# Will this change to a Trainium2 kernel pass its check?

The kernel runs 3 model parts in a row (unet, mamba780, pythia1b) on the 8 cores of one Trainium2 chip. It is written with Tile and Bass and kept as a source tree under src/, which a build step joins into one file. The check builds it, runs it in the instruction-level simulator with the race detector on, and compares the outputs with a reference. The source before the change passes.

## The change

~~~diff
--- a/src/common/consts.py
+++ b/src/common/consts.py
@@ -5,10 +5,8 @@
     ("identf", "const", 256, (128, 128), F32),
     ("ones", "const", 768, (128, 128), BF),
     ("onesf", "const", 1024, (128, 8), F32),
-    ("gaa", "act", 36224, (128, 128), F32),
-    ("gab", "act", 36736, (128, 128), F32),
-    ("gba", "act", 37248, (128, 128), F32),
-    ("gbb", "act", 37760, (128, 128), F32),
+    ("ga", "act", 36224, (128, 128), F32),
+    ("gb", "act", 36736, (128, 128), F32),
     ("qsel", "const", 1056, (128, 32), BF),
     ("negmask", "const", 1376, (128, 128), BF),
     ("sel", "const", 1632, (96, 6, 128), BF),
@@ -24,9 +22,8 @@
     ("dtrow", "const", 4960, (3, 96), BF),
     ("dtc", "const", 5152, (96, 5), F32),
     ("dtap", "const", 5184, (128, 5, 4, 128), BF),
-    ("vrow_b", "const", 10304, (10, 4, 32), BF),
-    ("rsel", "act", 38272, (10, 2, 512), BF),
-    ("gind", "act", 33184, (4, 2, 128), F32),
+    ("rsel", "act", 37248, (10, 3, 512), BF),
+    ("gind", "act", 33184, (4, 128), F32),
     ("mhalf", "const", 10624, (128, 1), F32),
     ("skipv", "const", 10656, (128, 3), F32),
     ("headsel", "act", 33184, (6, 3, 128), F32),
@@ -48,13 +45,11 @@
     g.memset(s.onesf[:], 1.0)
     g.memset(s.mhalf[:], -0.5)
     g.memset(s.gind[:], 0.0)
-    g.affine_select(out=s.gind[:, 0, 0:120].rearrange("g (a b) -> g a b", a=3), in_=s.gind[:, 0, 0:120].rearrange("g (a b) -> g a b", a=3),
-                    compare_op=OP.not_equal, fill=1.0, base=0, pattern=[[-1, 3], [0, 40]], channel_multiplier=1)
-    g.affine_select(out=s.gind[:, 0, 120:128], in_=s.gind[:, 0, 120:128], compare_op=OP.not_equal, fill=1.0, base=-3, pattern=[[0, 8]], channel_multiplier=1)
-    g.affine_select(out=s.gind[:, 1, :], in_=s.gind[:, 1, :], compare_op=OP.not_equal, fill=1.0, base=-3, pattern=[[0, 128]], channel_multiplier=1)
-    for n, (dst, src, to, part) in enumerate(((s.gaa, 0, 0, 40.0), (s.gab, 0, 1, 40.0), (s.gba, 1, 0, 160.0), (s.gbb, 1, 1, 160.0))):
-        nc.tensor.matmul(k.bank(7, 128, 128, 128 * n), lhsT=s.gind[:, src, :], rhs=s.gind[:, to, :], start=True, stop=True)
-        nc.vector.tensor_scalar(dst[:], k.bank(7, 128, 128, 128 * n), 1.0 / part, None, OP.mult)
+    by_group = s.gind[:].rearrange("g (a b c) -> g a b c", a=4, b=4)
+    g.affine_select(out=by_group, in_=by_group, compare_op=OP.not_equal, fill=1.0, base=0, pattern=[[0, 4], [-1, 4], [0, 8]], channel_multiplier=1)
+    nc.tensor.matmul(k.bank(7, 128, 128), lhsT=s.gind[:], rhs=s.gind[:], start=True, stop=True)
+    nc.vector.tensor_scalar(s.ga[:], k.bank(7, 128, 128), 1.0 / 40, None, OP.mult)
+    nc.vector.tensor_scalar(s.gb[:], k.bank(7, 128, 128), 1.0 / 160, None, OP.mult)
     g.memset(s.qsel[:], 0.0)
     for quarter in range(4):
         diagonal(nc, s.qsel[:], 32, 1.0, 32 * quarter)
@@ -97,9 +92,8 @@
         r = ROWS[name][0]
         for half in range(2):
             q.dma_start(out=s.vrow[r : r + 1, 32 * half : 32 * half + 32], in_=i["pythia1b_" + name][:, :])
-    for r in range(8):
-        q.dma_start(out=s.gam[16 * r : 16 * r + 16, 0:10], in_=i["mamba780_g_a"][160 * r : 160 * r + 160].rearrange("(c p) -> p c", p=16), allow_slow_non_contiguous=True)
-    q.dma_start(out=s.gam[:, 10:12], in_=i["mamba780_g_a"][1280:1536].rearrange("(c p) -> p c", p=128), allow_slow_non_contiguous=True)
+    q.dma_start(out=s.gam[:, 0:10], in_=i["mamba780_g_a"][0:1280].rearrange("(p c) -> p c", c=10))
+    q.dma_start(out=s.gam[:, 10:12], in_=i["mamba780_g_a"][1280:1536].rearrange("(p c) -> p c", c=2))
     nc.gpsimd.memset(s.dtrow[:], 0.0)
     for part in range(3):
         q.dma_start(out=s.dtrow[0:1, 32 * part : 32 * part + 6], in_=i["mamba780_dt_bias"][:].unsqueeze(0))
@@ -109,11 +103,10 @@
     q.dma_start(out=s.hsel[:], in_=table[k.own_row(), :].broadcast_to([128, 2]))
 def turn_vectors(k):
     nc, s = k.nc, k.s
-    nc.vector.tensor_copy(s.vrow_b[:], s.vrow_u[:, 128:160].unsqueeze(1).broadcast_to([10, 4, 32]))
-    for n, rows in enumerate((s.vrow_u[:, 0:128], s.vrow_b[:].rearrange("r g m -> r (g m)"))):
-        nc.tensor.matmul(k.bank(7, 128, 10, 16 * n), lhsT=rows, rhs=s.ident[0:10, 0:10], start=True, stop=True)
+    for n in range(2):
+        for q in range(4):
+            nc.tensor.matmul(k.bank(7, 128, 10, 16 * n)[32 * q : 32 * q + 32], lhsT=s.vrow_u[:, 4 if n else q : 160 : 5], rhs=s.ident[0:10, 0:10], start=True, stop=True)
         nc.vector.tensor_copy(s.uvec[:, :, n], k.bank(7, 128, 10, 16 * n))
-    nc.vector.memset(s.vrow_b[:, 1:4, :], 0.0)
     nc.tensor.matmul(k.bank(7, 128, 109, 64), lhsT=s.vrow[:], rhs=s.ident[0:109, 0:109], start=True, stop=True)
     nc.vector.tensor_copy(s.vv[:], k.bank(7, 128, 109, 64))
     nc.vector.memset(s.vv[64:128, ROWS["cos"][0] : ROWS["cos"][0] + 1], 1.0)
--- a/src/common/exchange.py
+++ b/src/common/exchange.py
@@ -13,10 +13,9 @@
     with opened(k, [m[0] for m in moves], len(moves)) as cc:
         for n, move in enumerate(moves):
             send(cc, n, [move])
-ROWS = "R (c p) f -> S (R p) c f"
+ROWS = "R (p c) f -> S (R p) c f"
 def send_channels(cc, pieces, a, b, cols):
-    for n in range(4):
-        send(cc, n, [(pieces[n][:, :, 0:cols], a[32 * n : 32 * n + 32, 0:cols], ROWS, dict(c=2, p=16))])
-    quarters = range(cols // 128)
-    send(cc, 4, [(pieces[4][:, :, 128 * g : 128 * g + 128], b[32 * g : 32 * g + 32], ROWS, dict(c=2, p=16)) for g in quarters])
+    for r in range(4):
+        send(cc, r, [(pieces[r][:, :, 0:cols], a[32 * r : 32 * r + 32, 0:cols], ROWS, dict(c=2, p=16))])
+    send(cc, 4, [(pieces[4][:, :, 128 * g : 128 * g + 128], b[32 * g : 32 * g + 32], ROWS, dict(c=2, p=16)) for g in range(cols // 128)])
 
--- a/src/common/groupnorm.py
+++ b/src/common/groupnorm.py
@@ -1,5 +1,5 @@
 from src.common.types import OP
-from src.unet.config import BIAS, EPS, MG, MSQ, MV, RSTD, SCALE, ST, VAR
+from src.unet.config import BIAS, EPS, MEAN, MG, MV, RSTD, SCALE, ST, VAR
 def scale_and_bias(k, first, second, vg, vb, pe, dve, pool):
     nc, n = k.nc, k.s.nrm
     v, t = nc.vector, nc.tensor
@@ -11,27 +11,25 @@
         v.bn_aggr(mv[:, 0:2], st).then_inc(k.dve, 1)
         v.wait_ge(k.dve, dve + 3 * i + 2)
         v.scalar_tensor_tensor(mv[:, 2:3], mv[:, 0:1], mv[:, 0:1], mv[:, 1:2], OP.mult, OP.add).then_inc(k.dve, 1)
-    mva, mvb = n[:, MV : MV + 3 : 2], n[:, MV + 3 : MV + 6 : 2]
     t.wait_ge(k.dve, dve + 6)
-    for at, from_a, from_b in ((0, k.s.gaa, k.s.gba), (2, k.s.gab, k.s.gbb)):
-        t.matmul(k.bank(7, 128, 2, at), lhsT=from_b[:], rhs=mvb, start=True, stop=False)
-        last = t.matmul(k.bank(7, 128, 2, at), lhsT=from_a[:], rhs=mva, start=False, stop=True)
-    last.then_inc(k.pe, 1)
-    mean, square = k.bank(7, 128, 4)[:, 0:4:2], k.bank(7, 128, 4)[:, 1:4:2]
+    t.matmul(k.bank(7, 128, 2), lhsT=k.s.gb[:], rhs=n[:, MV + 3 : MV + 6 : 2], start=True, stop=False)
+    t.matmul(k.bank(7, 128, 2), lhsT=k.s.ga[:], rhs=n[:, MV : MV + 3 : 2], start=False, stop=True).then_inc(k.pe, 1)
+    mean, square = k.bank(7, 128, 1), k.bank(7, 128, 1, 1)
     g, b = k.s.uvec[:, vg, :], k.s.uvec[:, vb, :]
     v.wait_ge(k.pe, pe + 1)
-    v.tensor_copy(n[:, MSQ : MSQ + 2], mean).then_inc(k.dve, 1)
+    v.tensor_copy(n[:, MEAN : MEAN + 1], mean).then_inc(k.dve, 1)
     v.wait_ge(k.dve, dve + 7)
-    v.tensor_tensor(n[:, VAR : VAR + 2], n[:, MSQ : MSQ + 2], mean, OP.mult).then_inc(k.dve, 1)
+    v.scalar_tensor_tensor(n[:, VAR : VAR + 1], n[:, MEAN : MEAN + 1], n[:, MEAN : MEAN + 1], square, OP.mult, OP.subtract, reverse1=True).then_inc(k.dve, 1)
     v.wait_ge(k.dve, dve + 8)
-    v.scalar_tensor_tensor(n[:, VAR : VAR + 2], square, EPS, n[:, VAR : VAR + 2], OP.add, OP.subtract).then_inc(k.dve, 1)
-    v.tensor_tensor(n[:, MG : MG + 2], n[:, MSQ : MSQ + 2], g, OP.mult).then_inc(k.dve, 1)
+    v.tensor_scalar(n[:, VAR : VAR + 1], n[:, VAR : VAR + 1], EPS, None, OP.add).then_inc(k.dve, 1)
+    v.tensor_scalar(n[:, MG : MG + 2], g, n[:, MEAN : MEAN + 1], None, OP.mult).then_inc(k.dve, 1)
     nc.gpsimd.wait_ge(k.dve, dve + 9)
-    nc.gpsimd.tensor_tensor(n[:, RSTD : RSTD + 2], n[:, VAR : VAR + 2], k.s.mhalf[:].broadcast_to([128, 2]), OP.pow).then_inc(k.pool, 1)
+    nc.gpsimd.tensor_tensor(n[:, RSTD : RSTD + 1], n[:, VAR : VAR + 1], k.s.mhalf[:], OP.pow).then_inc(k.pool, 1)
     v.wait_ge(k.dve, dve + 10)
     v.wait_ge(k.pool, pool + 1)
-    v.tensor_tensor(n[:, SCALE : SCALE + 2], n[:, RSTD : RSTD + 2], g, OP.mult)
+    rstd = n[:, RSTD : RSTD + 1]
+    v.tensor_scalar(n[:, SCALE : SCALE + 2], g, rstd, None, OP.mult)
     for tile in range(2):
-        v.scalar_tensor_tensor(n[:, BIAS + tile : BIAS + tile + 1], n[:, MG + tile : MG + tile + 1], n[:, RSTD + tile : RSTD + tile + 1], b[:, tile : tile + 1],
+        v.scalar_tensor_tensor(n[:, BIAS + tile : BIAS + tile + 1], n[:, MG + tile : MG + tile + 1], rstd, b[:, tile : tile + 1],
                                OP.mult, OP.subtract, reverse1=True).then_inc(k.dve, 1)
 
--- a/src/loads.py
+++ b/src/loads.py
@@ -1,24 +1,20 @@
-def by_core(w, cut, src):
-    for r in range(8):
-        yield w[16 * r : 16 * r + 16, 0:10, cut], src[160 * r : 160 * r + 160].rearrange("(c p) n -> p c n", p=16)
 def unet(k):
     s, i = k.s, k.i
     for w, name in ((s.wc1, "w_c1"), (s.wc2, "w_c2")):
-        for r in range(8):
-            for j in range(3):
-                yield w[16 * r : 16 * r + 16, j], i["unet_" + name][j, 160 * r : 160 * r + 160].rearrange("(c p) n -> p c n", p=16)
+        for j in (1, 0, 2):
+            yield w[:, j], i["unet_" + name][j].rearrange("(p c) n -> p c n", c=10)
     for n, own, sh in (("q", 0, 256), ("k", 128, 320), ("v", 384, 512)):
         src = i["unet_w_" + n]
-        yield from by_core(s.wqkv, slice(own, own + 128), k.own(src[:, :], 128))
-        yield from by_core(s.wqkv, slice(sh, sh + 64), k.shared(src[:, :]))
+        yield s.wqkv[:, :, own : own + 128], k.own(src[:, :], 128).rearrange("(p c) n -> p c n", c=10)
+        yield s.wqkv[:, :, sh : sh + 64], k.shared(src[:, :]).rearrange("(p c) n -> p c n", c=10)
     src = i["unet_w_o"]
     yield s.wo[:], src[0:1024, :].rearrange("(r p) n -> p r n", p=128)
     yield s.wos[:], src[1024:1280, :].rearrange("(i p) n -> p i n", p=64)
 def mamba(k):
     s, i = k.s, k.i
     for w, src in ((s.wdt, i["mamba780_w_dt"][:, :]), (s.wu, k.own(i["mamba780_w_u"][:, :], 384)), (s.wbc, i["mamba780_w_u"][:, 3072:3328]), (s.wz, i["mamba780_w_z"][:, :])):
-        yield from by_core(w, slice(None), src)
-        yield w[:, 10:12, :], src[1280:1536].rearrange("(c p) n -> p c n", p=128)
+        yield w[:, 0:10, :], src[0:1280].rearrange("(p c) n -> p c n", c=10)
+        yield w[:, 10:12, :], src[1280:1536].rearrange("(p c) n -> p c n", c=2)
     yield s.wmo[:], i["mamba780_w_o"][:, :].rearrange("(c p) n -> p c n", p=128)
 def pythia(k):
     s, i = k.s, k.i
--- a/src/mamba/intake.py
+++ b/src/mamba/intake.py
@@ -9,13 +9,13 @@
     with exchange.opened(k, [*(p[:] for p in out), rows], 6) as cc:
         exchange.send_channels(cc, out, s.y0a, s.y0b, T)
         exchange.send(cc, 5, [(rows, s.y0tok[:], "R p a c -> S p a (R c)", None)])
-    for q in range(16):
-        r, c = q // 10, q % 10
-        nc.sync.dma_start(out=s.xe[16 * (q % 8) : 16 * (q % 8) + 16, q // 8, :], in_=out[c // 2][16 * r : 16 * r + 16, c % 2, :])
+    for c in range(10):
+        n = 26 if c < 6 else 25
+        nc.sync.dma_start(out=s.xe[c // 2 : 5 * (n - 1) + c // 2 + 1 : 5, c % 2, :], in_=out[c % 5][0:n, c // 5, :])
     nc.sync.dma_start(out=k.y0d[:, 1280:1536], in_=k.y0d[:, 0:256])
     nc.sync.dma_start(out=k.o[0][:, :], in_=k.y0d[:, 0:1280])
 def chunk(s, c):
-    return getattr(s, f"xf{c // 2}")[:, c % 2, :] if c < 10 else s.xe[:, c - 10, :]
+    return getattr(s, f"xf{c % 5}")[:, c // 5, :] if c < 10 else s.xe[:, c - 10, :]
 def scale(k):
     nc, s = k.nc, k.s
     for c in range(CHUNKS):
--- a/src/unet/config.py
+++ b/src/unet/config.py
@@ -4,5 +4,5 @@
 EPS = 1e-6
 VEC = dict(g_r1=0, b_r1=1, b_c1c=2, time=3, g_r2=4, b_r2=5, b_c2c=6, g_at=7, b_at=8, b_o=9)
 Q_OWN, K_OWN, Q_SH, V_OWN = 0, 128, 256, 384
-ST, MV, MSQ, VAR, RSTD, MG, SCALE, BIAS = 0, 12, 18, 20, 22, 24, 26, 28
+ST, MV, MEAN, VAR, RSTD, MG, SCALE, BIAS = 0, 12, 18, 20, 22, 24, 26, 28
 
--- a/src/unet/conv.py
+++ b/src/unet/conv.py
@@ -5,32 +5,31 @@
 from src.unet.intake import pieces, silu
 ORDER = (1, 0, 2)
 def taps(k, w, h):
-    for i, piece in enumerate(h):
+    for r, piece in enumerate(h):
         for tile in (1, 0):
             for n in range(2 * TAPS):
-                c, j = 2 * i + n // TAPS, ORDER[n % TAPS]
+                c, j = n // TAPS, ORDER[n % TAPS]
                 lo, hi = max(0, 1 - j), T - max(0, j - 1)
-                step = 6 * i + n
-                g = step % 4
-                out = k.bank(2)[32 * g : 32 * g + 32] if tile else k.bank(0)
-                m = k.nc.tensor.matmul(out[:, lo:hi], lhsT=w[:, j, c, 128:160] if tile else w[:, j, c, 0:128], rhs=piece[:, n // TAPS, lo + j - 1 : hi + j - 1],
-                                       start=False, stop=step >= (26 if tile else 29))
-            if i == 4:
+                for q in range(4) if tile == 0 else ((6 * r + n) % 4,):
+                    m = k.nc.tensor.matmul(k.bank(2 * tile)[32 * q : 32 * q + 32, lo:hi], lhsT=w[:, j, 5 * c + r, 4 if tile else q : 160 : 5],
+                                           rhs=piece[:, c, lo + j - 1 : hi + j - 1], start=False, stop=6 * r + n >= (26 if tile else 29))
+            if r == 4:
                 m.then_inc(k.pe, 1)
 def conv(k, which, w, src, dst, vg, vb):
     nc, s, n = k.nc, k.s, k.s.nrm
     t = nc.tensor
     h, out = pieces(k, src), pieces(k, dst)
     with exchange.opened(k, [p[:] for p in out], 5) as cc:
-        used = [s.nrm[:], s.uvec[:], s.gaa[:], s.gab[:], s.gba[:], s.gbb[:], s.mhalf[:], *k.whole(0, 2, 7)]
-        done = {(k.pe, 4): [w[:], *(p[:] for p in h), s.qsel[:], s.vrow_u[:], s.vrow_b[:], s.rsel[:], s.pb[:], *([s.ident[:], s.x0a[:], s.x0b[:]] if which else [])],
+        used = [s.nrm[:], s.uvec[:], s.ga[:], s.gb[:], s.mhalf[:], *k.whole(0, 2, 7)]
+        done = {(k.pe, 4): [w[:], *(p[:] for p in h), s.qsel[:], s.vrow_u[:], s.rsel[:], s.pb[:], *([s.ident[:], s.x0a[:], s.x0b[:]] if which else [])],
                 (k.dve, 12 + 2 * which): used, (k.pool, 1): used, (k.act, 3): used}
         done[(k.dve, 14) if which else (k.act, 3)] = [s.hla[:], s.hlb[:], *used]
         if which:
             done[(k.act, 3)] = [s.x1a[:], s.x1b[:], s.pb[:], *used]
         with k.tc.tile_critical(name=f"unet_conv{which}", done=done):
-            t.matmul(k.bank(0), lhsT=s.vrow_u[:, 0:128], rhs=s.rsel[:, which, :], start=True, stop=False)
-            t.matmul(k.bank(2), lhsT=s.vrow_b[:].rearrange("r g m -> r (g m)"), rhs=s.rsel[:, which, :], start=True, stop=False)
+            for q in range(4):
+                t.matmul(k.bank(0)[32 * q : 32 * q + 32], lhsT=s.vrow_u[:, q:160:5], rhs=s.rsel[:, which, :], start=True, stop=False)
+                t.matmul(k.bank(2)[32 * q : 32 * q + 32], lhsT=s.vrow_u[:, 4:160:5], rhs=s.rsel[:, 2 if q else which, :], start=True, stop=False)
             if which:
                 t.matmul(k.bank(0), lhsT=s.ident[:], rhs=s.x0a[:], start=False, stop=False)
                 t.matmul(k.bank(1, 128, 128), lhsT=s.ident[:], rhs=s.x0b[:], start=True, stop=False)
--- a/src/unet/intake.py
+++ b/src/unet/intake.py
@@ -13,14 +13,15 @@
     nc, s = k.nc, k.s
     out = pieces(k, "a")
     with exchange.opened(k, [p[:] for p in out], 5) as cc:
-        used = [s.nrm[:], s.uvec[:], s.gaa[:], s.gab[:], s.gba[:], s.gbb[:], s.mhalf[:], *k.whole(0, 7)]
+        used = [s.nrm[:], s.uvec[:], s.ga[:], s.gb[:], s.mhalf[:], *k.whole(0, 7)]
         done = {(k.pe, 3): [s.xt[:], s.ident[:]], (k.act, 3): [s.x0a[:], s.x0b[:], s.hla[:]], (k.act, 4): [s.hlb[:], *used], (k.dve, 12): used, (k.pool, 1): used}
         with k.tc.tile_critical(name="unet_intake", done=done):
             for g in range(4):
-                last = nc.tensor.matmul(k.bank(1, 128, 128)[32 * g : 32 * g + 32], lhsT=s.xt[:, g, 128:160], rhs=s.ident[:], start=True, stop=True)
+                last = nc.tensor.matmul(k.bank(1, 128, 128)[32 * g : 32 * g + 32], lhsT=s.xt[:, g, 4:160:5], rhs=s.ident[:], start=True, stop=True)
             last.then_inc(k.pe, 1)
             for g in range(4):
-                last = nc.tensor.matmul(k.bank(0, 128, 128, 128 * g), lhsT=s.xt[:, g, 0:128], rhs=s.ident[:], start=True, stop=True)
+                for r in range(4):
+                    last = nc.tensor.matmul(k.bank(0, 128, 128, 128 * g)[32 * r : 32 * r + 32], lhsT=s.xt[:, g, r:160:5], rhs=s.ident[:], start=True, stop=True)
             last.then_inc(k.pe, 1)
             nc.scalar.wait_ge(k.dve, 1)
             nc.scalar.copy(s.x0b[:], k.bank(1, 128, 128)).then_inc(k.act, 1)
--- a/src/unet/proj.py
+++ b/src/unet/proj.py
@@ -6,9 +6,10 @@
     chunks = [(s.wo[:, r, :], s.mixo_all[:, r, :]) for r in range(8)]
     chunks += [(s.wos[:, i, :], s.mixs_all[:].rearrange("p r f -> p (r f)")[:, i * T : i * T + T]) for i in range(4)]
     for n, (w, x) in enumerate(chunks):
-        t.matmul(k.bank(2)[32 * (n % 4) : 32 * (n % 4) + 32], lhsT=w[:, 128:160], rhs=x, start=n < 4, stop=n >= 8)
+        t.matmul(k.bank(2)[32 * (n % 4) : 32 * (n % 4) + 32], lhsT=w[:, 4:160:5], rhs=x, start=n < 4, stop=n >= 8)
     for n, (w, x) in enumerate(chunks):
-        t.matmul(k.bank(0), lhsT=w[:, 0:128], rhs=x, start=n == 0, stop=n == 11)
+        for q in range(4):
+            t.matmul(k.bank(0)[32 * q : 32 * q + 32], lhsT=w[:, q:160:5], rhs=x, start=n == 0, stop=n == 11)
     nc.scalar.copy(s.pb[:], k.bank(2))
     for g in range(4):
         t.matmul(k.bank(1, 128, 128)[32 * g : 32 * g + 32], lhsT=s.qsel[:], rhs=s.pb[:, 128 * g : 128 * g + 128], start=True, stop=True)
@@ -16,7 +17,9 @@
         nc.vector.scalar_tensor_tensor(y[:], ps, s.uvec[:, VEC["b_o"], tile : tile + 1], x1[:], OP.add, OP.add)
     for g in range(4):
         t.matmul(k.bank(4, 128, 128, g * 128), lhsT=s.y0a[:, g * 128 : g * 128 + 128], rhs=s.ident[:], start=True, stop=True)
-    nc.scalar.copy(s.y0tok[:, :, 0:128], k.bank(4).rearrange("p (g m) -> p g m", g=4))
+    tok = s.y0tok[:].rearrange("p g (m r) -> p g r m", r=5)
+    for g in range(4):
+        nc.scalar.copy(tok[:, g, 0:4, :], k.bank(4, 128, 128, g * 128).rearrange("p (r m) -> p r m", r=4))
     t.matmul(k.bank(5, 128, 128), lhsT=s.y0b[:], rhs=s.ident[:], start=True, stop=True)
-    nc.scalar.copy(s.y0tok[:, :, 128:160], k.bank(5, 128, 128).rearrange("p (g m) -> p g m", g=4))
+    nc.scalar.copy(tok[:, :, 4, :], k.bank(5, 128, 128).rearrange("p (g m) -> p g m", g=4))
 
--- a/src/unet/qkv.py
+++ b/src/unet/qkv.py
@@ -11,7 +11,7 @@
     x = pieces(k, "a")
     for b, at in ((0, Q_OWN), (1, K_OWN), (2, Q_SH)):
         for c in range(CHUNKS):
-            nc.tensor.matmul(k.bank(b), lhsT=s.wqkv[:, c, at : at + 128], rhs=x[c // 2][:, c % 2, :], start=c == 0, stop=c == CHUNKS - 1)
+            nc.tensor.matmul(k.bank(b), lhsT=s.wqkv[:, c, at : at + 128], rhs=x[c % 5][:, c // 5, :], start=c == 0, stop=c == CHUNKS - 1)
     for h in range(2):
         rows = slice(64 * h, 64 * h + 64)
         v.tensor_scalar(s.qh[0:64, h, :], k.bank(0)[rows], col(s, "bq_own")[rows], None, OP.add)
@@ -25,7 +25,7 @@
     for tt in range(4):
         b = 3 + tt % 2
         for c in range(CHUNKS):
-            nc.tensor.matmul(k.bank(b, 128, 192), lhsT=x[c // 2][:, c % 2, tt * 128 : tt * 128 + 128], rhs=s.wqkv[:, c, V_OWN : V_OWN + 192],
+            nc.tensor.matmul(k.bank(b, 128, 192), lhsT=x[c % 5][:, c // 5, tt * 128 : tt * 128 + 128], rhs=s.wqkv[:, c, V_OWN : V_OWN + 192],
                              start=c == 0, stop=c == CHUNKS - 1)
         nc.scalar.copy(s.vaug[:, tt, :, 0:64], k.bank(b, 128, 192).rearrange("p (h e) -> p h e", h=3))
 
~~~

## Review

The change sets the channel order of the U-Net so that a partition p holds the ten consecutive channels 10p to 10p+9. Which files does src/ hold, so that each reader and writer of the renamed or reshaped tiles can be found?

~~~text
$ wc -l src/*
    1 src/NAME
  206 src/build.py
   33 src/common/arena.py
  130 src/common/consts.py
   21 src/common/exchange.py
   36 src/common/groupnorm.py
   21 src/common/kit.py
    3 src/common/stream.py
    8 src/common/types.py
   30 src/loads.py
   27 src/main.py
    9 src/mamba/config.py
   27 src/mamba/intake.py
   17 src/mamba/output.py
   36 src/mamba/plan.py
   53 src/mamba/project.py
   38 src/mamba/ssd.py
   28 src/pythia/attention.py
   12 src/pythia/cache.py
    8 src/pythia/config.py
   33 src/pythia/intake.py
   30 src/pythia/mlp.py
   43 src/pythia/plan.py
   19 src/pythia/qkv.py
   34 src/schedule.py
   33 src/unet/attention.py
    7 src/unet/config.py
   58 src/unet/conv.py
   31 src/unet/intake.py
   36 src/unet/plan.py
   21 src/unet/proj.py
   30 src/unet/qkv.py
 1119 total
~~~

src holds 32 files. In src/common/consts.py the change puts ga and gb in place of gaa to gbb, moves and enlarges rsel, reshapes gind where it lies and drops vrow_b. Which tiles lie at the act and const offsets touched?

~~~text
$ cat -n src/common/consts.py | sed -n '1,80p'
1	import numpy as np
2	from src.common.types import BF, F32, OP
3	TENSORS = [
4	    ("ident", "const", 0, (128, 128), BF),
5	    ("identf", "const", 256, (128, 128), F32),
6	    ("ones", "const", 768, (128, 128), BF),
7	    ("onesf", "const", 1024, (128, 8), F32),
8	    ("gaa", "act", 36224, (128, 128), F32),
9	    ("gab", "act", 36736, (128, 128), F32),
10	    ("gba", "act", 37248, (128, 128), F32),
11	    ("gbb", "act", 37760, (128, 128), F32),
12	    ("qsel", "const", 1056, (128, 32), BF),
13	    ("negmask", "const", 1376, (128, 128), BF),
14	    ("sel", "const", 1632, (96, 6, 128), BF),
15	    ("nsel", "const", 3168, (96, 6), BF),
16	    ("pswap", "const", 3200, (128, 128), F32),
17	    ("vrow_u", "const", 3712, (10, 160), BF),
18	    ("uvec", "const", 4032, (128, 10, 2), F32),
19	    ("vrow", "const", 4128, (109, 128), BF),
20	    ("vv", "const", 4384, (128, 109), F32),
21	    ("gam", "const", 4832, (128, 12), BF),
22	    ("gamf", "const", 4864, (128, 12), F32),
23	    ("hsel", "const", 4928, (128, 2), F32),
24	    ("dtrow", "const", 4960, (3, 96), BF),
25	    ("dtc", "const", 5152, (96, 5), F32),
26	    ("dtap", "const", 5184, (128, 5, 4, 128), BF),
27	    ("vrow_b", "const", 10304, (10, 4, 32), BF),
28	    ("rsel", "act", 38272, (10, 2, 512), BF),
29	    ("gind", "act", 33184, (4, 2, 128), F32),
30	    ("mhalf", "const", 10624, (128, 1), F32),
31	    ("skipv", "const", 10656, (128, 3), F32),
32	    ("headsel", "act", 33184, (6, 3, 128), F32),
33	]
34	NEG = -(2.0**100)
35	ROWS = dict(g_a=(0, 16), b_a=(16, 16), g_m=(32, 16), b_m=(48, 16), b_q=(64, 2), b_k=(66, 2), b_v=(68, 2), b_up=(70, 8),
36	            taps=(78, 20), g_o=(98, 3), bq_own=(101, 1), bk_own=(102, 1), bv_own=(103, 1), bq_sh=(104, 1), bk_sh=(105, 1),
37	            bv_sh=(106, 1), cos=(107, 1), sin=(108, 1))
38	def diagonal(nc, t, shape, fill, shift=0):
39	    nc.gpsimd.affine_select(out=t, in_=t, compare_op=OP.not_equal, fill=fill, base=-shift, pattern=[[-1, shape]], channel_multiplier=1)
40	def build(k):
41	    nc, s = k.nc, k.s
42	    g = nc.gpsimd
43	    g.memset(s.ident[:], 0.0)
44	    diagonal(nc, s.ident[:], 128, 1.0)
45	    g.memset(s.identf[:], 0.0)
46	    diagonal(nc, s.identf[:], 128, 1.0)
47	    g.memset(s.ones[:], 1.0)
48	    g.memset(s.onesf[:], 1.0)
49	    g.memset(s.mhalf[:], -0.5)
50	    g.memset(s.gind[:], 0.0)
51	    g.affine_select(out=s.gind[:, 0, 0:120].rearrange("g (a b) -> g a b", a=3), in_=s.gind[:, 0, 0:120].rearrange("g (a b) -> g a b", a=3),
52	                    compare_op=OP.not_equal, fill=1.0, base=0, pattern=[[-1, 3], [0, 40]], channel_multiplier=1)
53	    g.affine_select(out=s.gind[:, 0, 120:128], in_=s.gind[:, 0, 120:128], compare_op=OP.not_equal, fill=1.0, base=-3, pattern=[[0, 8]], channel_multiplier=1)
54	    g.affine_select(out=s.gind[:, 1, :], in_=s.gind[:, 1, :], compare_op=OP.not_equal, fill=1.0, base=-3, pattern=[[0, 128]], channel_multiplier=1)
55	    for n, (dst, src, to, part) in enumerate(((s.gaa, 0, 0, 40.0), (s.gab, 0, 1, 40.0), (s.gba, 1, 0, 160.0), (s.gbb, 1, 1, 160.0))):
56	        nc.tensor.matmul(k.bank(7, 128, 128, 128 * n), lhsT=s.gind[:, src, :], rhs=s.gind[:, to, :], start=True, stop=True)
57	        nc.vector.tensor_scalar(dst[:], k.bank(7, 128, 128, 128 * n), 1.0 / part, None, OP.mult)
58	    g.memset(s.qsel[:], 0.0)
59	    for quarter in range(4):
60	        diagonal(nc, s.qsel[:], 32, 1.0, 32 * quarter)
61	    g.memset(s.rsel[:], 0.0)
62	    for n, row in ((0, 2), (0, 3), (1, 6)):
63	        g.affine_select(out=s.rsel[:, n, :], in_=s.rsel[:, n, :], compare_op=OP.not_equal, fill=1.0, base=-row, pattern=[[0, 512]], channel_multiplier=1)
64	    g.memset(s.negmask[:], 0.0)
65	    g.affine_select(out=s.negmask[:], in_=s.negmask[:], compare_op=OP.is_ge, fill=NEG, base=0, pattern=[[1, 128]], channel_multiplier=-1)
66	    g.memset(s.sel[:], 0.0)
67	    g.memset(s.nsel[:], 0.0)
68	    for part in range(3):
69	        g.affine_select(out=s.sel[:], in_=s.sel[:], compare_op=OP.not_equal, fill=1.0, base=-32 * part, pattern=[[-1, 6], [0, 128]], channel_multiplier=1)
70	        g.affine_select(out=s.nsel[:], in_=s.nsel[:], compare_op=OP.not_equal, fill=-1.0, base=-32 * part, pattern=[[-1, 6]], channel_multiplier=1)
71	    g.memset(s.pswap[:], 0.0)
72	    diagonal(nc, s.pswap[:, 0:32], 32, -1.0, 32)
73	    diagonal(nc, s.pswap[:, 32:64], 32, 1.0, 0)
74	def load_vectors(k):
75	    nc, s, i = k.nc, k.s, k.i
76	    q = nc.sync
77	    for row, name in enumerate(("g_r1", "b_r1", "b_c1c", "time", "g_r2", "b_r2", "b_c2c", "g_at", "b_at", "b_o")):
78	        src = i["unet_" + name]
79	        q.dma_start(out=s.vrow_u[row : row + 1, :], in_=src[:, :] if name == "time" else src[:].unsqueeze(0))
80	    nc.gpsimd.memset(s.vrow[:], 0.0)
~~~

src/common/consts.py shows gaa to gbb at act 36224 to 38272 and rsel behind them to 40320. The hazards are shared bytes at act 37248, strided stationary operands, counts in groupnorm, partial-bank accumulation and channel order in the exchange. How does conv place its waits and increments?

~~~text
$ cat -n src/unet/conv.py | sed -n '1,58p'
1	from src.common import exchange
2	from src.common.groupnorm import scale_and_bias
3	from src.common.types import FN, OP
4	from src.unet.config import BIAS, SCALE, T, TAPS, VEC
5	from src.unet.intake import pieces, silu
6	ORDER = (1, 0, 2)
7	def taps(k, w, h):
8	    for i, piece in enumerate(h):
9	        for tile in (1, 0):
10	            for n in range(2 * TAPS):
11	                c, j = 2 * i + n // TAPS, ORDER[n % TAPS]
12	                lo, hi = max(0, 1 - j), T - max(0, j - 1)
13	                step = 6 * i + n
14	                g = step % 4
15	                out = k.bank(2)[32 * g : 32 * g + 32] if tile else k.bank(0)
16	                m = k.nc.tensor.matmul(out[:, lo:hi], lhsT=w[:, j, c, 128:160] if tile else w[:, j, c, 0:128], rhs=piece[:, n // TAPS, lo + j - 1 : hi + j - 1],
17	                                       start=False, stop=step >= (26 if tile else 29))
18	            if i == 4:
19	                m.then_inc(k.pe, 1)
20	def conv(k, which, w, src, dst, vg, vb):
21	    nc, s, n = k.nc, k.s, k.s.nrm
22	    t = nc.tensor
23	    h, out = pieces(k, src), pieces(k, dst)
24	    with exchange.opened(k, [p[:] for p in out], 5) as cc:
25	        used = [s.nrm[:], s.uvec[:], s.gaa[:], s.gab[:], s.gba[:], s.gbb[:], s.mhalf[:], *k.whole(0, 2, 7)]
26	        done = {(k.pe, 4): [w[:], *(p[:] for p in h), s.qsel[:], s.vrow_u[:], s.vrow_b[:], s.rsel[:], s.pb[:], *([s.ident[:], s.x0a[:], s.x0b[:]] if which else [])],
27	                (k.dve, 12 + 2 * which): used, (k.pool, 1): used, (k.act, 3): used}
28	        done[(k.dve, 14) if which else (k.act, 3)] = [s.hla[:], s.hlb[:], *used]
29	        if which:
30	            done[(k.act, 3)] = [s.x1a[:], s.x1b[:], s.pb[:], *used]
31	        with k.tc.tile_critical(name=f"unet_conv{which}", done=done):
32	            t.matmul(k.bank(0), lhsT=s.vrow_u[:, 0:128], rhs=s.rsel[:, which, :], start=True, stop=False)
33	            t.matmul(k.bank(2), lhsT=s.vrow_b[:].rearrange("r g m -> r (g m)"), rhs=s.rsel[:, which, :], start=True, stop=False)
34	            if which:
35	                t.matmul(k.bank(0), lhsT=s.ident[:], rhs=s.x0a[:], start=False, stop=False)
36	                t.matmul(k.bank(1, 128, 128), lhsT=s.ident[:], rhs=s.x0b[:], start=True, stop=False)
37	            taps(k, w, h)
38	            nc.scalar.wait_ge(k.pe, 1)
39	            nc.scalar.copy(s.pb[:], k.bank(2)).then_inc(k.act, 1)
40	            t.wait_ge(k.act, 1)
41	            for g in range(4):
42	                last = t.matmul(k.bank(1, 128, 128)[32 * g : 32 * g + 32], lhsT=s.qsel[:], rhs=s.pb[:, 128 * g : 128 * g + 128], start=not which, stop=True)
43	            last.then_inc(k.pe, 1)
44	            scale_and_bias(k, (0, k.bank(0), 2), (1, k.bank(1, 128, 128), 3), vg, vb, pe=3, dve=0, pool=0)
45	            if which:
46	                for tile, (hl, x1, ps) in enumerate(((s.hla, s.x1a, k.bank(0)), (s.hlb, s.x1b, k.bank(1, 128, 128)))):
47	                    nc.vector.wait_ge(k.act, 2 + tile)
48	                    nc.vector.wait_ge(k.dve, 11 + tile)
49	                    nc.vector.tensor_scalar(hl[:], ps, n[:, SCALE + tile : SCALE + tile + 1], n[:, BIAS + tile : BIAS + tile + 1], OP.mult, OP.add).then_inc(k.dve, 1)
50	                    nc.scalar.wait_ge(k.dve, 1 + 3 * tile)
51	                    nc.scalar.copy(x1[:], ps).then_inc(k.act, 1)
52	            else:
53	                silu(k, 0)
54	        exchange.send_channels(cc, out, s.hla, s.hlb, T)
55	def first(k):
56	    conv(k, 0, k.s.wc1, "a", "b", VEC["g_r2"], VEC["b_r2"])
57	def second(k):
58	    conv(k, 1, k.s.wc2, "b", "a", VEC["g_at"], VEC["b_at"])
~~~

conv increments pe after each tile of the fifth piece, once after qsel and once in groupnorm, so four still close the matmul tiles, and act 1 still guards pb. In which direction does ROWS map the sent tile onto the pieces, and how many queue entries and waits does send make?

~~~text
$ cat -n src/common/exchange.py | sed -n '1,21p'
1	from contextlib import contextmanager
2	from src.common.types import GROUP
3	@contextmanager
4	def opened(k, outs, pieces):
5	    with k.tc.collective(replica_groups=GROUP, shared_outs=outs, sems=pieces) as cc:
6	        yield cc
7	def send(cc, n, blocks):
8	    inc = 0
9	    for out, in_, pattern, sizes in blocks:
10	        inc += cc.remote_dma_broadcast_einops(out, in_, remote_sem=cc.sems[n], repeat=pattern, sizes=sizes)
11	    cc.wait_inc(cc.sems[n], inc, acquire=list({id(b[0].tensor): b[0] for b in blocks}.values()) if len(blocks) == 1 else [b[0] for b in blocks])
12	def gather(k, moves):
13	    with opened(k, [m[0] for m in moves], len(moves)) as cc:
14	        for n, move in enumerate(moves):
15	            send(cc, n, [move])
16	ROWS = "R (c p) f -> S (R p) c f"
17	def send_channels(cc, pieces, a, b, cols):
18	    for n in range(4):
19	        send(cc, n, [(pieces[n][:, :, 0:cols], a[32 * n : 32 * n + 32, 0:cols], ROWS, dict(c=2, p=16))])
20	    quarters = range(cols // 128)
21	    send(cc, 4, [(pieces[4][:, :, 128 * g : 128 * g + 128], b[32 * g : 32 * g + 32], ROWS, dict(c=2, p=16)) for g in quarters])
~~~

exchange.py shows ROWS reading the left side from the sent tile and the right side into each piece, one remote_dma_broadcast_einops per block, with the wait amount taken from its return value. Which library lines define that function?

~~~text
$ grep -rnE 'remote_dma_broadcast_einops|def remote_dma_broadcast' lib/concourse
(library or docs, not printed)
~~~

That search pointed to lib/concourse/bass_core_rust.pyi line 284 and a descriptor bound at line 556, to lib/concourse/bass.py line 811 and to lib/concourse/tile.py line 952; whether interleaved rows encode stays open. For the shared bytes: src/unet/plan.py is the plan of the U-Net tiles. Which of its tiles lie in act between 33184 and 40320?

~~~text
$ cat -n src/unet/plan.py | sed -n '1,36p'
1	from src.common.types import BF, F32
2	TENSORS = [
3	    ("wc1", "w_unet", 0, (128, 3, 10, 160), BF),
4	    ("wc2", "w_unet", 9600, (128, 3, 10, 160), BF),
5	    ("wqkv", "w_unet", 19200, (128, 10, 576), BF),
6	    ("wo", "w_unet", 30720, (128, 8, 160), BF),
7	    ("wos", "w_unet", 33280, (64, 4, 160), BF),
8	    *[(f"ha{n}", "act", 2048 * n, (128, 2, 512), BF) for n in range(5)],
9	    *[(f"hb{n}", "act", 10240 + 2048 * n, (128, 2, 512), BF) for n in range(5)],
10	    ("mixo_all", "act", 10240, (128, 8, 512), BF),
11	    ("mixs_all", "act", 18432, (64, 8, 256), BF),
12	    ("x1a", "act", 22528, (128, 512), F32),
13	    ("x1b", "act", 24576, (128, 128), F32),
14	    ("x0a", "act", 25088, (128, 512), BF),
15	    ("x0b", "act", 26112, (128, 128), BF),
16	    ("hla", "act", 26368, (128, 512), BF),
17	    ("hlb", "act", 27392, (128, 128), BF),
18	    ("pb", "act", 27648, (128, 512), BF),
19	    ("nrm", "act", 28672, (128, 32), F32),
20	    ("xt", "act", 28800, (128, 4, 160), BF),
21	    ("qh", "act", 30080, (65, 3, 512), BF),
22	    ("kh", "act", 33152, (65, 3, 512), BF),
23	    ("vaug", "act", 36224, (128, 4, 3, 66), BF),
24	    ("y0a", "act", 30080, (128, 512), BF),
25	    ("y0b", "act", 31104, (128, 128), BF),
26	    ("y0tok", "act", 31360, (128, 4, 160), BF),
27	    ("pt", "late", 0, (128, 2, 4, 512), BF),
28	    ("mixtok", "late", 8192, (128, 4, 192), BF),
29	    ("mixo", "late", 9728, (128, 512), BF),
30	    ("mixs", "late", 10752, (64, 256), BF),
31	    ("negm", "late", 11264, (128, 12), F32),
32	    ("negmb", "late", 11328, (128, 12), BF),
33	    ("rec", "late", 11360, (128, 12), F32),
34	    ("qlo", "late", 0, (64, 256), F32),
35	    ("qhi", "late", 1024, (64, 256), F32),
36	]
~~~

vaug lies in act 36224 to 37808 (4*3*66*2 bytes), so it overlapped gaa, gab, gba and gbb before and overlaps ga, gb and the new rsel from 37248 now; gind shrinks under headsel. Which engines write vaug, and when?

~~~text
$ cat -n src/unet/qkv.py | sed -n '1,30p'
1	from src.common.consts import ROWS
2	from src.common.types import OP
3	from src.unet.config import CHUNKS, K_OWN, Q_OWN, Q_SH, V_OWN
4	from src.unet.intake import pieces
5	def col(s, name):
6	    r = ROWS[name][0]
7	    return s.vv[:, r : r + 1]
8	def project(k):
9	    nc, s = k.nc, k.s
10	    v = nc.vector
11	    x = pieces(k, "a")
12	    for b, at in ((0, Q_OWN), (1, K_OWN), (2, Q_SH)):
13	        for c in range(CHUNKS):
14	            nc.tensor.matmul(k.bank(b), lhsT=s.wqkv[:, c, at : at + 128], rhs=x[c // 2][:, c % 2, :], start=c == 0, stop=c == CHUNKS - 1)
15	    for h in range(2):
16	        rows = slice(64 * h, 64 * h + 64)
17	        v.tensor_scalar(s.qh[0:64, h, :], k.bank(0)[rows], col(s, "bq_own")[rows], None, OP.add)
18	        v.tensor_scalar(s.kh[0:64, h, :], k.bank(1)[rows], col(s, "bk_own")[rows], None, OP.add)
19	    v.tensor_scalar(s.kh[0:64, 2, :], k.bank(2)[64:128], col(s, "bk_sh")[0:64], None, OP.add)
20	    v.tensor_scalar(s.qlo[:], k.bank(2, 64, 256), col(s, "bq_sh")[0:64], s.hsel[0:64, 0:1], OP.add, OP.mult)
21	    v.tensor_scalar(s.qhi[:], k.bank(2, 64, 256, 256), col(s, "bq_sh")[0:64], s.hsel[0:64, 1:2], OP.add, OP.mult)
22	    v.tensor_add(s.qh[0:64, 2, 0:256], s.qlo[:], s.qhi[:])
23	    v.memset(s.kh[64:65, :, :], 1.0)
24	    v.memset(s.vaug[:, :, :, 64:65], 1.0)
25	    for tt in range(4):
26	        b = 3 + tt % 2
27	        for c in range(CHUNKS):
28	            nc.tensor.matmul(k.bank(b, 128, 192), lhsT=x[c // 2][:, c % 2, tt * 128 : tt * 128 + 128], rhs=s.wqkv[:, c, V_OWN : V_OWN + 192],
29	                             start=c == 0, stop=c == CHUNKS - 1)
30	        nc.scalar.copy(s.vaug[:, tt, :, 0:64], k.bank(b, 128, 192).rearrange("p (h e) -> p h e", h=3))
~~~

vaug is written by nc.vector.memset and nc.scalar.copy, both after project's first matmuls on x in program order. src/mamba/intake.py rebuilds the extra chunks xe by strided row copies in the change. Which tiles and queues do those copies read and write?

~~~text
$ cat -n src/mamba/intake.py | sed -n '1,27p'
1	from src.common.consts import rsqrt
2	from src.common import exchange
3	from src.common.types import OP
4	from src.mamba.config import CHUNKS, D, EPS, T
5	def receive(k):
6	    nc, s = k.nc, k.s
7	    out = [s.xf0, s.xf1, s.xf2, s.xf3, s.xf4]
8	    rows = k.y0d[:, 0:1280].rearrange("(a p) c -> p a c", p=128)
9	    with exchange.opened(k, [*(p[:] for p in out), rows], 6) as cc:
10	        exchange.send_channels(cc, out, s.y0a, s.y0b, T)
11	        exchange.send(cc, 5, [(rows, s.y0tok[:], "R p a c -> S p a (R c)", None)])
12	    for q in range(16):
13	        r, c = q // 10, q % 10
14	        nc.sync.dma_start(out=s.xe[16 * (q % 8) : 16 * (q % 8) + 16, q // 8, :], in_=out[c // 2][16 * r : 16 * r + 16, c % 2, :])
15	    nc.sync.dma_start(out=k.y0d[:, 1280:1536], in_=k.y0d[:, 0:256])
16	    nc.sync.dma_start(out=k.o[0][:, :], in_=k.y0d[:, 0:1280])
17	def chunk(s, c):
18	    return getattr(s, f"xf{c // 2}")[:, c % 2, :] if c < 10 else s.xe[:, c - 10, :]
19	def scale(k):
20	    nc, s = k.nc, k.s
21	    for c in range(CHUNKS):
22	        nc.vector.tensor_scalar(s.xg[:, c, :], chunk(s, c), s.gamf[:, c : c + 1], None, OP.mult)
23	    for c in range(CHUNKS):
24	        nc.gpsimd.tensor_tensor(s.sq[:], chunk(s, c), chunk(s, c), OP.mult)
25	        nc.tensor.matmul(k.bank(7, 128, T), lhsT=s.ones[:], rhs=s.sq[:], start=c == 0, stop=c == CHUNKS - 1)
26	    nc.vector.tensor_scalar(s.rbc[:], k.bank(7, 128, T), 1.0 / D, EPS, OP.mult, OP.add)
27	    rsqrt(k, s.rbc[:], s.rbc[:])
~~~

xe's copies take row n of chunk c to channel 10n+c, which fits 2p+c' up to partition 5*25+2=127. Still open are the stationary operands of stride 5 with K of 10 and M of 32 at partitions 32q. What do docs say of partial PE tiles, strides and their order?

~~~text
$ grep -rnE 'tile_position|tile_size|[Rr]ow group|column group|FWL|fast weight|LdWeights.*strid|strid.*[Ss]tationary' docs/trainium-docs/engines
(library or docs, not printed)
~~~

Line 431 of docs/trainium-docs/engines/01-tensor-engine.md says that a tile's row follows from where the operands start and its column from where the output starts, at 0, 32, 64 or 96, and line 389 names a reorder window. Do lines 383 to 440 say what order holds between matmuls of different column tiles on one bank and what an increment then covers?

~~~text
$ cat -n docs/trainium-docs/engines/01-tensor-engine.md | sed -n '383,442p'
(library or docs, not printed)
~~~

Line 405 there reports from traces that matmuls end in program order, so that one increment on the last tile is sound, and line 406 adds that for tiles of unequal length the profiler's estimated ends leave that order, while one increment on the last matmul was still seen to wait for the others (timing only); line 433 says that two row tiles collide if they write one bank and quadrant with nothing ordering them, and here each matmul's operands start at row 0. The encoding of the broadcast is still open. Does lib/concourse name the two run dimensions dim_i and dim_j of the broadcast word with a stride rule that interleaved rows could break?

~~~text
$ grep -rnE 'dim_i\b|dim_j\b|stride_[ij]\b|src_stride|in_stride' lib/concourse
(library or docs, not printed)
~~~

The stub lists src_stride_i, src_stride_j, dst_stride_i and dst_stride_j beside dim_i and dim_j, so c and p likely carry independent strides and interleaved rows likely encode. For groupnorm: how do lines 1 to 36 index MV per tile, and which counts guard MSQ, VAR and RSTD?

~~~text
$ cat -n src/common/groupnorm.py | sed -n '1,36p'
1	from src.common.types import OP
2	from src.unet.config import BIAS, EPS, MG, MSQ, MV, RSTD, SCALE, ST, VAR
3	def scale_and_bias(k, first, second, vg, vb, pe, dve, pool):
4	    nc, n = k.nc, k.s.nrm
5	    v, t = nc.vector, nc.tensor
6	    for i, (tile, ap, ready) in enumerate((first, second)):
7	        st, mv = n[:, ST + 6 * tile : ST + 6 * tile + 6], n[:, MV + 3 * tile : MV + 3 * tile + 3]
8	        v.wait_ge(k.pe, ready)
9	        v.bn_stats(st, ap).then_inc(k.dve, 1)
10	        v.wait_ge(k.dve, dve + 3 * i + 1)
11	        v.bn_aggr(mv[:, 0:2], st).then_inc(k.dve, 1)
12	        v.wait_ge(k.dve, dve + 3 * i + 2)
13	        v.scalar_tensor_tensor(mv[:, 2:3], mv[:, 0:1], mv[:, 0:1], mv[:, 1:2], OP.mult, OP.add).then_inc(k.dve, 1)
14	    mva, mvb = n[:, MV : MV + 3 : 2], n[:, MV + 3 : MV + 6 : 2]
15	    t.wait_ge(k.dve, dve + 6)
16	    for at, from_a, from_b in ((0, k.s.gaa, k.s.gba), (2, k.s.gab, k.s.gbb)):
17	        t.matmul(k.bank(7, 128, 2, at), lhsT=from_b[:], rhs=mvb, start=True, stop=False)
18	        last = t.matmul(k.bank(7, 128, 2, at), lhsT=from_a[:], rhs=mva, start=False, stop=True)
19	    last.then_inc(k.pe, 1)
20	    mean, square = k.bank(7, 128, 4)[:, 0:4:2], k.bank(7, 128, 4)[:, 1:4:2]
21	    g, b = k.s.uvec[:, vg, :], k.s.uvec[:, vb, :]
22	    v.wait_ge(k.pe, pe + 1)
23	    v.tensor_copy(n[:, MSQ : MSQ + 2], mean).then_inc(k.dve, 1)
24	    v.wait_ge(k.dve, dve + 7)
25	    v.tensor_tensor(n[:, VAR : VAR + 2], n[:, MSQ : MSQ + 2], mean, OP.mult).then_inc(k.dve, 1)
26	    v.wait_ge(k.dve, dve + 8)
27	    v.scalar_tensor_tensor(n[:, VAR : VAR + 2], square, EPS, n[:, VAR : VAR + 2], OP.add, OP.subtract).then_inc(k.dve, 1)
28	    v.tensor_tensor(n[:, MG : MG + 2], n[:, MSQ : MSQ + 2], g, OP.mult).then_inc(k.dve, 1)
29	    nc.gpsimd.wait_ge(k.dve, dve + 9)
30	    nc.gpsimd.tensor_tensor(n[:, RSTD : RSTD + 2], n[:, VAR : VAR + 2], k.s.mhalf[:].broadcast_to([128, 2]), OP.pow).then_inc(k.pool, 1)
31	    v.wait_ge(k.dve, dve + 10)
32	    v.wait_ge(k.pool, pool + 1)
33	    v.tensor_tensor(n[:, SCALE : SCALE + 2], n[:, RSTD : RSTD + 2], g, OP.mult)
34	    for tile in range(2):
35	        v.scalar_tensor_tensor(n[:, BIAS + tile : BIAS + tile + 1], n[:, MG + tile : MG + tile + 1], n[:, RSTD + tile : RSTD + tile + 1], b[:, tile : tile + 1],
36	                               OP.mult, OP.subtract, reverse1=True).then_inc(k.dve, 1)
~~~

MV is indexed by tile, and the dve and pool counts in lines 15 to 36 are: dve 6 before the matmuls, 7 to 10 for mean, variance and MG, pool 1 before RSTD's use. The step of 5 in xe's destination and the interleaved broadcast stay likely rather than shown. So do the strided stationary operands and the order on the shared bytes. The open question is what the check on the changed kernel prints, and whether either open point makes it refuse.

## Verdict

1. The change makes channel 10p+c the order of the conv and qkv weights, the pieces and the first ten chunks of gam and the mamba input weights; their last two chunks hold 1280+2p+c, and xe holds channel 2p+c: partition 32q+m of tile a holds local channel 5m+q, tile b holds 5m+4. With m=2p+c, piece r gives chunk 5c+r, which conv's w index, qkv's x[c % 5][:, c // 5] and mamba's chunk use.
2. Memory: ga, gb and rsel end at 37248+3072=40320, as rsel did (38272+2048). vaug (36224 to 37808) now also covers the start of rsel; qkv.py lines 24 and 30 write it after project's first matmuls, and done lists rsel under pe 4. Tile's tracking of that overlap was not read, but it likely orders them.
3. Groupnorm: weights give 32/40+32/160=1; groups are m//8 in both tiles. dve 7 to 10 and pool 1 still guard MEAN, VAR, MG and RSTD.
4. PE: the tensor-engine page reports from its traces that matmuls end in program order and, for tiles of unequal length, whose estimated ends leave that order, that one increment on the last matmul was still seen to wait for the others (timing only); so the last quadrant's increment likely covers all four. Row tiles start at 0. Zero rows of rsel keep the bias in one quarter of bank 2.
5. xe: row n of chunk c lands at partition 5n+c//2, at most 127.
6. Open: acceptance of the partition step 5 and of interleaved broadcast rows. The stub's separate source and destination strides make the latter likely. The heaviest risk is a wrong channel mapping, which works out consistent.

Forecast: passes.

## The check

~~~text
tile_stack_unet_mamba780_pythia1b.py: 30 modules, 933 lines
Relative error of output 0 in the simulator: 3.063e-03
Relative error of output 1 in the simulator: 4.573e-03
Relative error of output 2 in the simulator: 5.529e-03
1 passed
~~~

## What the pass rests on

The check passed, with relative errors of 3.063e-03 to 5.529e-03. The count that deserves a test is the dve + 9 wait of gpsimd in groupnorm, since the change makes the EPS step a separate in-place write of VAR before it. Which accesses does the race detector compare, by the lines in lib/concourse that name it?

~~~text
$ grep -rnE 'RaceCondition|race_detect|SemaphoreRace' lib/concourse
(library or docs, not printed)
~~~

In which order does src/common/groupnorm.py of the changed kernel hold the gpsimd wait and the in-place EPS step?

~~~text
$ grep -rnE 'wait_ge|VAR|RSTD|MEAN' src/common/groupnorm.py
2:from src.unet.config import BIAS, EPS, MEAN, MG, MV, RSTD, SCALE, ST, VAR
8:        v.wait_ge(k.pe, ready)
10:        v.wait_ge(k.dve, dve + 3 * i + 1)
12:        v.wait_ge(k.dve, dve + 3 * i + 2)
14:    t.wait_ge(k.dve, dve + 6)
19:    v.wait_ge(k.pe, pe + 1)
20:    v.tensor_copy(n[:, MEAN : MEAN + 1], mean).then_inc(k.dve, 1)
21:    v.wait_ge(k.dve, dve + 7)
22:    v.scalar_tensor_tensor(n[:, VAR : VAR + 1], n[:, MEAN : MEAN + 1], n[:, MEAN : MEAN + 1], square, OP.mult, OP.subtract, reverse1=True).then_inc(k.dve, 1)
23:    v.wait_ge(k.dve, dve + 8)
24:    v.tensor_scalar(n[:, VAR : VAR + 1], n[:, VAR : VAR + 1], EPS, None, OP.add).then_inc(k.dve, 1)
25:    v.tensor_scalar(n[:, MG : MG + 2], g, n[:, MEAN : MEAN + 1], None, OP.mult).then_inc(k.dve, 1)
26:    nc.gpsimd.wait_ge(k.dve, dve + 9)
27:    nc.gpsimd.tensor_tensor(n[:, RSTD : RSTD + 1], n[:, VAR : VAR + 1], k.s.mhalf[:], OP.pow).then_inc(k.pool, 1)
28:    v.wait_ge(k.dve, dve + 10)
29:    v.wait_ge(k.pool, pool + 1)
30:    rstd = n[:, RSTD : RSTD + 1]
~~~

The search gave the exception classes without the comparison rule, and lines 22 to 27 of groupnorm.py hold two writes of VAR by vector, at dve + 8 and dve + 9, before gpsimd reads it. Is the count in line 26 what keeps the second write ahead of that read?

The gpsimd wait for dve + 9 in line 26 orders the pow that reads VAR behind the vector instruction of line 24, which rewrites VAR with EPS added. The change makes that a separate in-place write after the variance itself, which is complete at dve + 8. With the wait one lower, the bytes are already written, so no unwritten read should arise, but gpsimd reads VAR while vector may be rewriting it. No later wait orders that pair, so the check should fail with a data race on nrm.

~~~diff
--- a/src/common/groupnorm.py
+++ b/src/common/groupnorm.py
@@ -23,7 +23,7 @@
     v.wait_ge(k.dve, dve + 8)
     v.tensor_scalar(n[:, VAR : VAR + 1], n[:, VAR : VAR + 1], EPS, None, OP.add).then_inc(k.dve, 1)
     v.tensor_scalar(n[:, MG : MG + 2], g, n[:, MEAN : MEAN + 1], None, OP.mult).then_inc(k.dve, 1)
-    nc.gpsimd.wait_ge(k.dve, dve + 9)
+    nc.gpsimd.wait_ge(k.dve, dve + 8)
     nc.gpsimd.tensor_tensor(n[:, RSTD : RSTD + 1], n[:, VAR : VAR + 1], k.s.mhalf[:], OP.pow).then_inc(k.pool, 1)
     v.wait_ge(k.dve, dve + 10)
     v.wait_ge(k.pool, pool + 1)
~~~

The detector likely raises RaceCondition on nrm's VAR column, between the vector tensor_scalar of groupnorm.py line 24 and the gpsimd pow of line 27, first in unet_intake.

~~~text
tile_stack_unet_mamba780_pythia1b.py: 30 modules, 933 lines
E   concourse.bass_interp.WorkerRaceCondition: Worker process crashed during simulation: 1 (exit code 1), 2 (exit code 1), 3 (exit code 1), 4 (exit code 1), 5 (exit code 1), 6 (exit code 1), 7 (exit code 1), 8 (exit code 1)
E   Worker 1 raised bass_rust.RaceCondition: Single-core race (core 0)
E   WRITE(timed_kernel/nrm_144) without proper synchronization with prior op READ(timed_kernel/nrm_144) which is Pool instruction #62, but this WRITE is only synchronized with Pool instructions through #41.
E   Prior Instruction I-476 :  PL TensorTensor wait:S[dve]>=8 out=[dt.float32@timed_kernel/nrm_144_set+22:[[32, 128], [1, 1]]] in=[dt.float32@timed_kernel/nrm_144_set+20:[[32, 128], [1, 1]], dt.float32@timed_kernel/mhalf_117_set:[[1, 128], [1, 1]]] op=AluOpType.pow  update:S[pool]++1 layer=timed_kernel
E   Current Instruction I-473 : DVE TensorScalarPtr wait:S[dve]>=8 out=[dt.float32@timed_kernel/nrm_144_set+20:[[32, 128], [1, 1]]] in=[dt.float32@timed_kernel/nrm_144_set+20:[[32, 128], [1, 1]], 0.000001] op0=AluOpType.add reverse0=False op1=AluOpType.bypass reverse1=False apply_transpose=False is_tensor_scalar_addr=False is_scalar_tensor_tensor=False is_tensor_tensor_scan=False negate_second_output=False  update:S[dve]++1 layer=timed_kernel
E   Prior READ AP: PhysicalAccessPattern(ap=[[32, 128], [1, 1]], offset=20, dtype=dt.float32, dynamic_ap_info=None, memref='timed_kernel/nrm_144', memsetref='timed_kernel/nrm_144_set', shape_register=None, bass_ap=None)
E   Current WRITE AP: PhysicalAccessPattern(ap=[[32, 128], [1, 1]], offset=20, dtype=dt.float32, dynamic_ap_info=None, memref='timed_kernel/nrm_144', memsetref='timed_kernel/nrm_144_set', shape_register=None, bass_ap=None)
E   Shadow view of prior READ:223
E   Shadow view of current WRITE:223
E   Prior Instruction Traceback:
E     File "test_sim_stack_unet_mamba780_pythia1b.py", line 1161, in test_tile_stack_unet_mamba780_pythia1b
E       _rtest()
E     File "test_sim_stack_unet_mamba780_pythia1b.py", line 867, in test_tile_stack_unet_mamba780_pythia1b
E       _ret = tile_stack_unet_mamba780_pythia1b_kernel(tc, ins, outs)
E     File "src/main.py:27, in tile_stack_unet_mamba780_pythia1b_kernel
E       schedule__run(k)
E     File "src/schedule.py:13, in schedule__run
E       unet_intake__intake(k)
E     File "src/unet/intake.py:30, in unet_intake__intake
E       common_groupnorm__scale_and_bias(k, (1, k.bank(1, 128, 128), 1), (0, k.bank(0), 2), unet_config__VEC["g_r1"], unet_config__VEC["b_r1"], pe=2, dve=0, pool=0)
E     File "src/common/groupnorm.py:27, in common_groupnorm__scale_and_bias
E       nc.gpsimd.tensor_tensor(n[:, unet_config__RSTD : unet_config__RSTD + 1], n[:, unet_config__VAR : unet_config__VAR + 1], k.s.mhalf[:], common_types__OP.pow).then_inc(k.pool, 1)
E   Current Instruction Traceback:
E     File "test_sim_stack_unet_mamba780_pythia1b.py", line 1161, in test_tile_stack_unet_mamba780_pythia1b
E       _rtest()
E     File "test_sim_stack_unet_mamba780_pythia1b.py", line 867, in test_tile_stack_unet_mamba780_pythia1b
E       _ret = tile_stack_unet_mamba780_pythia1b_kernel(tc, ins, outs)
E     File "src/main.py:27, in tile_stack_unet_mamba780_pythia1b_kernel
E       schedule__run(k)
E     File "src/schedule.py:13, in schedule__run
E       unet_intake__intake(k)
E     File "src/unet/intake.py:30, in unet_intake__intake
E       common_groupnorm__scale_and_bias(k, (1, k.bank(1, 128, 128), 1), (0, k.bank(0), 2), unet_config__VEC["g_r1"], unet_config__VEC["b_r1"], pe=2, dve=0, pool=0)
E     File "src/common/groupnorm.py:24, in common_groupnorm__scale_and_bias
E       v.tensor_scalar(n[:, unet_config__VAR : unet_config__VAR + 1], n[:, unet_config__VAR : unet_config__VAR + 1], unet_config__EPS, None, common_types__OP.add).then_inc(k.dve, 1)
E   caused by RuntimeError: in instruction I-473: OpDebugInfo(OpDebugInfoData { op_name: None, tensorizer_id: None, filename: Some("tile_stack_unet_mamba780_pythia1b.py"), lineno: Some(527), bass_funcname: Some("common_groupnorm__scale_and_bias"), kernel_name: Some("test_tile_stack_unet_mamba780_pythia1b:timed_kernel"), 
E   (The other workers' errors are in this exception's `raised`, and on stderr.)
1 failed
~~~

## Why

The change passes with one channel order: in the conv and qkv weights and mamba's first ten chunks, chunk c of partition p holds channel 10p+c, and piece r gives chunk 5c+r. ROWS in src/common/exchange.py puts row 2p+c of a 32-row block into chunk c of its piece, and conv reads chunk c of piece r with weight chunk 5c+r. The passing run bears out the whole and isolates no part of this order.

In src/common/groupnorm.py vector writes VAR twice, reaching dve + 8 and dve + 9. With gpsimd's wait lowered to dve + 8, the check raised RaceCondition on nrm in unet_intake, between the pow's read and the EPS write.

The pow on VAR held where gpsimd waited for the count of the second vector write, and raced in the run where it waited for the first.

Read before the verdict: src/common/consts.py:1-80, src/unet/conv.py:1-58, src/common/exchange.py:1-21, src/unet/plan.py:1-36, src/unet/qkv.py:1-30, src/mamba/intake.py:1-27, docs/trainium-docs/engines/01-tensor-engine.md:383-442, src/common/groupnorm.py:1-36.
